# Will this change to a Trainium2 kernel pass its check?

The kernel runs 3 model parts in a row (gpt2xl, stablelm, starcoder3) on the 8 cores of one Trainium2 chip. It is written with Tile and Bass and kept as a source tree under src/, which a build step joins into one file. The check builds it, runs it in the instruction-level simulator with the race detector on, and compares the outputs with a reference. The source before the change passes.

## The change

~~~diff
--- a/src/common/consts.py
+++ b/src/common/consts.py
@@ -12,6 +12,10 @@
     g.affine_select(m.mask_kq, m.mask_kq, [[1, 128]], ALU.is_ge, NEVER, base=0, channel_multiplier=-1)
     g.memset(m.ones, 1.0)
     g.memset(m.minus_half, -0.5)
+    g.memset(m.V[:, :, :, 64:65], 1.0)
+    for t in m.KTr:
+        m.nc.scalar.copy(t[64:65, :, :].rearrange("p s t -> p (s t)").rearrange("p (n e) -> p n e", e=128),
+                         m.ones[64:65, :].unsqueeze(1).to_broadcast([1, 12, 128]))
 def rows(queue, stage, vector, at, n):
     full = n // 128
     queue.dma_start(stage[at:at + full, :], vector[0:full * 128].rearrange("(r c) -> r c", c=128))
--- a/src/common/lines.py
+++ b/src/common/lines.py
@@ -13,6 +13,10 @@
                 continue
             self.seen[mark[0].name] = mark[1]
             self.e.wait_ge(mark[0].sem, mark[1])
+    def mark(self):
+        return self, self.n, self.part
+    def settle(self):
+        self.wait(self.mark())
 class Section:
     def __init__(self, m, serial):
         self.m, self.ends, self.serial = m, {}, serial
--- a/src/gpt2xl/front.py
+++ b/src/gpt2xl/front.py
@@ -6,31 +6,32 @@
 def run(m):
     with section(m, "front") as s:
         x = [loads.x(m, s, b) for b in range(3)]
-        w = {n: loads.heads(m, s, dst, "w_" + n) for n, dst in (("v", m.wv), ("q", m.wq), ("k", m.wk))}
-        m.nc.vector.memset(m.KTr[0][64:65, :, :], 1.0)
-        m.nc.vector.memset(m.KTr[1][64:65, :, :], 1.0)
-        m.nc.vector.memset(m.V[:, :, :, 64:65], 1.0)
-        stage, bv = vectors.second(m, s)
-        centred, turned, x_free, xhat_free, used = {}, {}, {}, {}, 0
+        m.pid = m.nc.sync.partition_id()
+        w = {"V": loads.heads(m, s, m.wv, "w_v")}
+        stage, bv = vectors.of_heads(m, s)
+        w["Q"] = loads.heads(m, s, m.wq, "w_q")
+        centred, turned, x_free, xhat_free, used, cols = {}, {}, {}, {}, 0, None
         for step in ORDER:
             b = int(step[1])
             if step[0] == "C":
                 if b > 2:
                     x.append(loads.x(m, s, b, *x_free[b - 3]))
                 centred[b], x_free[b] = norm1.centre(m, s, b, x[b], (xhat_free.get(b - 2),))
+                if b == 0:
+                    w["K"] = loads.heads(m, s, m.wk, "w_k")
                 if b == 5:
+                    vectors.rest(m, s)
                     loads.big(m, s)
                 continue
             if step[0] == "T":
                 turned[b], xhat_free[b] = norm1.turn(m, s, b, centred[b])
                 continue
             bank, used = m.bank[4 + used % 4], used + 1
-            if step == "V0":
-                cols = consts.turned(m, s, m.stage1b, m.cols1, 26, 37, m.bank[7], stage)
             if step[0] == "V":
-                qkv.values(m, s, b, bank, w["v"], bv, *turned[b])
-            else:
-                ready = [mark for i in range(3) for mark in turned[3 * b + i]]
-                wt, dst, bias = (m.wq, m.QT, 52) if step[0] == "Q" else (m.wk, m.KTr, 54)
-                qkv.heads(m, s, wt, dst, bias, b, int(step[2]), bank, w[step[0].lower()], cols, *ready)
+                qkv.values(m, s, b, bank, w["V"], bv, *turned[b])
+                continue
+            cols = cols or consts.turned(m, s, m.stage1b, m.cols1, 26, 4, bank, stage)
+            ready = [mark for i in range(3) for mark in turned[3 * b + i]]
+            wt, dst, bias = (m.wq, m.QT, 26) if step[0] == "Q" else (m.wk, m.KTr, 28)
+            qkv.heads(m, s, wt, dst, bias, b, int(step[2]), bank, w[step[0]], cols, *ready)
 
--- a/src/gpt2xl/norm2.py
+++ b/src/gpt2xl/norm2.py
@@ -14,14 +14,15 @@
     pad = [m.pool.tick(m.nc.gpsimd.memset(t[64:128, 12, :], 0.0)) for t in m.h2own]
     s.last(m.pool, *m.h2own)
     tiles = [(128 * k, c.krows(k)) for k in range(c.KT)]
-    gains, biases = columns(m, 26, 39)
+    gains, biases = columns(m, 30, 43)
     for h, (lo, hi) in enumerate(c.HALVES):
         ps = flip.transposes(m, s, m.xhat2[lo:hi, :], tiles, banks[2 * h:2 * h + 2], 9, *ready)
         dst = lambda k, t=m.h2own[h]: t[0:c.krows(k), k, :]
         flip.scaled(m, s, ps, dst, gains, biases, *pad)
     return ready
 def with_bias(m, s, loaded, ready):
-    m.pool.wait(*loaded, *ready, (m.pool, m.pool.n, m.pool.part))
+    m.pool.settle()
+    m.pool.wait(*loaded, *ready)
     mark = m.pool.tick(m.nc.gpsimd.tensor_tensor(m.xres, m.xres, m.rowd, ALU.add))
     s.last(m.pool, m.xres, m.rowd)
     return mark
--- a/src/gpt2xl/plan.py
+++ b/src/gpt2xl/plan.py
@@ -29,7 +29,8 @@
     m.rowb = p("rowb", "D", 3200, [112, c.D])
     m.rowd = p("rowd", "G", 10752, [112, c.D])
     m.stage1 = p("stage1", "H", 0, [26, 128])
-    m.stage1b = p("stage1b", "H", 256, [37, 128])
+    m.stage1b = p("stage1b", "H", 256, [4, 128])
+    m.stage1c = p("stage1c", "H", 512, [33, 128])
     m.st = [p(f"st{i}", "K", at, [128, 4, 6], F32) for i, at in enumerate((2304, 2112))]
     m.mv = [p(f"mv{i}", "K", at, [128, 4], F32) for i, at in enumerate((2400, 2208))]
     m.mx = p("mx", "K", 1760, [128, 3, 2], F32)
--- a/src/gpt2xl/project.py
+++ b/src/gpt2xl/project.py
@@ -2,10 +2,13 @@
 from src.common import flip, gemm
 from src.gpt2xl import config as c
 ALU = mybir.AluOpType
-def residual(m, s, loaded):
+def residual(m, s, free, loaded):
     g = m.nc.gpsimd
+    m.pool.settle()
+    m.pool.wait(free)
     m.pool.wait(m.pool.tick(g.memset(m.xres[32:64, :], 0.0)), *loaded)
     for lo, hi in c.HALVES:
+        m.pool.settle()
         mark = m.pool.tick(g.tensor_tensor(m.xres[lo:hi, :], m.xown[lo:hi, :], m.rowb[lo:hi, :], ALU.add))
     s.last(m.pool, m.xres, m.xown, m.rowb)
     return mark
--- a/src/gpt2xl/up.py
+++ b/src/gpt2xl/up.py
@@ -2,13 +2,15 @@
 from src.common import gemm
 from src.gpt2xl import config as c
 ACT = mybir.ActivationFunctionType
-def run(m, s, half, banks):
+def run(m, s, half, banks, after_first=None):
     nc = m.nc
     for f in range(c.FT):
         r, bank = c.frows(f), banks[(c.FT * half + f) % len(banks)]
         ps = bank.f32[0:r, 0:c.HALF]
         pairs = [(m.wup[0:c.krows(k), k, 128 * f:128 * f + r], m.h2T[half][0:c.krows(k), :, k, :]) for k in range(c.KT)]
         read = gemm.chain(m, s, ps, bank, pairs)
+        if after_first and not f:
+            after_first(read)
         m.act.wait(read)
         dst = m.hid[half][0:r, f, :].rearrange("p (b o a) -> p o b a", b=3, o=8)
         mark = m.act.tick(nc.scalar.activation(dst, ps.rearrange("p (o b a) -> p o b a", o=8, b=3), ACT.Gelu_apprx_tanh,
--- a/src/gpt2xl/vectors.py
+++ b/src/gpt2xl/vectors.py
@@ -3,23 +3,30 @@
 from src.gpt2xl import config as c
 def first(m):
     m.nc.vector.memset(m.stage1, 0.0)
+    m.nc.vector.memset(m.stage1c, 0.0)
     for n, name in enumerate(("g_a", "b_a")):
         rows(m.nc.scalar, m.stage1, m.ins["gpt2xl_" + name], 13 * n, c.D)
 def heads(m, name, v):
-    at = 26 + 2 * name
+    at = 2 * name
     own = lambda lo, n: v[bass.ds(m.pid * 192 + lo, n)][None, :]
     return [(m.stage1b[at:at + 1, :], own(0, 128)), (m.stage1b[at + 1:at + 2, 0:64], own(128, 64)), (m.stage1b[at + 1:at + 2, 64:128], v[1536:1600][None, :])]
-def second(m, s):
+def of_heads(m, s):
     i = m.ins
-    mark = m.dve.tick(m.nc.vector.memset(m.stage1b, 0.0))
-    s.last(m.dve, m.stage1b)
-    parts = heads(m, 0, i["gpt2xl_b_q"]) + heads(m, 1, i["gpt2xl_b_k"])
-    parts += row_parts(m.stage1b, i["gpt2xl_g_m"], 0, c.D) + row_parts(m.stage1b, i["gpt2xl_b_m"], 13, c.D)
-    parts += row_parts(m.stage1b, i["gpt2xl_b_up"], 30, c.FF)
-    stage = m.stream.load(s, m.stage1b, parts, mark)
+    stage = m.stream.load(s, m.stage1b, heads(m, 0, i["gpt2xl_b_q"]) + heads(m, 1, i["gpt2xl_b_k"]))
     v = i["gpt2xl_b_v"]
     bv = m.stream.load(s, m.bv, [(m.bv[:, 0:192], v[bass.ds(m.pid * 192, 192)][None, :]), (m.bv[:, 192:256], v[1536:1600][None, :])])
     return stage, bv
+def rest(m, s):
+    i, parts = m.ins, []
+    for name, at, n in (("g_m", 0, c.D), ("b_m", 13, c.D), ("b_up", 26, c.FF)):
+        parts += row_parts(m.stage1c, i["gpt2xl_" + name], at, n)
+    m.stream.load(s, m.stage1c, parts)
+    parts = []
+    for name, at, n in (("stablelm_g_m", 0, 2048), ("stablelm_b_m", 16, 2048), ("starcoder3_g_a", 32, 3072), ("starcoder3_b_a", 56, 3072)):
+        parts += row_parts(m.stage2, i[name], at, n)
+    m.stream.load(s, m.stage2, parts)
+    for dst, name in ((m.cosb, "cos"), (m.sinb, "sin")):
+        m.stream.load(s, dst, [(dst, i["starcoder3_" + name][0:1, :].to_broadcast([72, 64]))])
 def row_parts(stage, v, at, n):
     full = n // 128
     parts = [(stage[at:at + full, :], v[0:full * 128].rearrange("(r c) -> r c", c=128))]
--- a/src/main.py
+++ b/src/main.py
@@ -17,7 +17,7 @@
     }
 def tile_stack_gpt2xl_stablelm_starcoder3_kernel(tc, ins, outs):
     nc = tc.nc
-    m = SimpleNamespace(tc=tc, nc=nc, outs=[o[:, :] for o in outs], arena=Arena(nc), pid=nc.partition_id())
+    m = SimpleNamespace(tc=tc, nc=nc, outs=[o[:, :] for o in outs], arena=Arena(nc), pid=None)
     m.ins = {k: v[tuple(slice(None) for _ in v.shape)] for k, v in ins.items()}
     m.bank = m.arena.bank
     tables.place(m)
--- a/src/schedule.py
+++ b/src/schedule.py
@@ -19,27 +19,27 @@
     for dst, name in names:
         m.stream.load(s, dst, tiled(dst, m.ins[name]), *after)
 def prologue(m):
+    vectors.first(m)
     consts.make(m)
-    vectors.first(m)
+    scratch = m.mixT.rearrange("p k t -> p (k t)")
+    consts.pick(m, scratch[:, 0:128].rearrange("p (r a) -> p r a", r=8))
+    constants3.pick8(m, scratch[0:64, 128:192].rearrange("p (r a) -> p r a", r=8))
+    constants3.make(m)
     consts.columns(m, m.stage1, m.cols1, 26, 0)
-def constants(m):
-    consts.pick(m, m.mixT.rearrange("p k t -> p (k t)")[:, 0:128].rearrange("p (r a) -> p r a", r=8))
-    constants3.pick8(m, m.mixT.rearrange("p k t -> p (k t)")[0:64, 128:192].rearrange("p (r a) -> p r a", r=8))
-    constants3.make(m)
-    for a, name, d in ((0, "stablelm_g_m", 2048), (16, "stablelm_b_m", 2048), (32, "starcoder3_g_a", 3072), (56, "starcoder3_b_a", 3072)):
-        consts.rows(m.nc.scalar, m.stage2, m.ins[name], a, d)
-    consts.columns(m, m.stage2, m.cols2, 80, 1)
 def gpt2xl_attention(m):
     front.run(m)
-    constants(m)
     with section(m, "own") as s:
         rows = loads.owned(m, s)
         keys3.load(m, s, m.Kn, "k_past")
+        weights(m, s, [(m.wg, "stablelm_w_gate"), (m.wu, "stablelm_w_up")])
         for t in (m.mixown, m.mix24):
             m.pool.tick(m.nc.gpsimd.memset(t[32:64, :, :], 0.0))
         s.last(m.pool, m.mixown, m.mix24)
-        project.residual(m, s, rows)
-        weights(m, s, [(m.wg, "stablelm_w_gate"), (m.wu, "stablelm_w_up")])
+        m.pool.settle()
+        constants3.signed_sine(m, s)
+        staged = consts.turned(m, s, m.stage1c, m.cols1, 30, 33, m.bank[6])
+        consts.turned(m, s, m.stage2, m.cols2, 0, 80, m.bank[7])
+        project.residual(m, s, staged, rows)
     state = ({}, {}, {})
     attention.run_a(m, state)
     exchanges.scatter_mix(m, 0)
@@ -54,13 +54,10 @@
     exchanges.gather_h2(m)
     with section(m, "keys") as s:
         keys3.turn(m, s, m.bank[2:6])
-    for h in range(2):
-        with section(m, f"up{h}") as s:
-            if h:
-                weights(m, s, [(m.wd2, "stablelm_w_down")])
-            read = up.run(m, s, h, m.bank[0:4])
-            if h:
-                keys3.load(m, s, m.V3, "v_past", read)
+    with section(m, "up0") as s:
+        up.run(m, s, 0, m.bank[0:4], lambda mark: (weights(m, s, [(m.wd2, "stablelm_w_down")], mark), keys3.load(m, s, m.V3, "v_past")))
+    with section(m, "up1") as s:
+        up.run(m, s, 1, m.bank[0:4])
 def block(m, b, banks, before=None):
     with section(m, f"down{b}") as s:
         if before:
@@ -80,24 +77,24 @@
         enter2.turn(m, s, centred[0], m.bank[4])
     enter2.gather(m)
     enter3.gather_residual(m)
+    exchanges.gather_y0(m, 0)
     block(m, 5, m.bank[5:8] + m.bank[0:1])
 def stablelm(m):
     with section(m, "hidden_a") as s:
-        for f in range(2):
-            hidden2.run(m, s, f, m.bank[1 + 2 * f:3 + 2 * f])
-        weights(m, s, [(m.w3[:, :, 0:384], "starcoder3_w_q")])
+        for f in range(4):
+            hidden2.run(m, s, f, m.bank[1 + 2 * (f % 2):3 + 2 * (f % 2)])
+            if not f:
+                after = m.pe.mark()
+                weights(m, s, [(m.w3[:, :, 0:384], "starcoder3_w_q"), (m.w3[:, :, 384:416], "starcoder3_w_k"), (m.w3[:, :, 416:448], "starcoder3_w_v")], after)
+                m.stream.load(s, m.b3, [(m.b3[:, a:a + n], m.ins["starcoder3_" + name][None, :]) for a, name, n in ((0, "b_q", 384), (384, "b_k", 32), (416, "b_v", 32))])
+                m.stream.load(s, m.bo3, [(m.bo3, m.ins["starcoder3_b_o"][None, :])])
     with section(m, "finish_b") as s:
         finish.run(m, s, 1, m.bank[5:8], c1.CHUNKS)
-    exchanges.gather_y0(m, 0)
     exchanges.gather_y0(m, 1)
     with section(m, "hidden_b") as s:
-        weights(m, s, [(m.w3[:, :, 384:416], "starcoder3_w_k"), (m.w3[:, :, 416:448], "starcoder3_w_v")])
-        for f in range(2, c2.FT):
-            read = hidden2.run(m, s, f, m.bank[1 + 2 * (f % 2):3 + 2 * (f % 2)])
+        for f in range(4, c2.FT):
+            hidden2.run(m, s, f, m.bank[1 + 2 * (f % 2):3 + 2 * (f % 2)])
         down2.pad(m, s)
-        weights(m, s, [(m.wo3, "starcoder3_w_o")], read)
-        m.stream.load(s, m.b3, [(m.b3[:, a:a + n], m.ins["starcoder3_" + name][None, :]) for a, name, n in ((0, "b_q", 384), (384, "b_k", 32), (416, "b_v", 32))])
-        m.stream.load(s, m.bo3, [(m.bo3, m.ins["starcoder3_b_o"][None, :])])
     with section(m, "down2_0") as s:
         down2.run(m, s, 0, m.bank[4:8])
     enter3.gather_parts(m)
@@ -107,10 +104,12 @@
 def starcoder3(m):
     with section(m, "enter3") as s:
         mark = enter3.rows(m, s, m.bank[4:8])
+        weights(m, s, [(m.wo3, "starcoder3_w_o")], mark)
         ready = enter3.centre(m, s, mark)
         h3 = enter3.turn(m, s, ready, m.bank[0])
         project3.run(m, s, h3, m.bank[1])
     project3.scatter(m)
+    m.nc.sync.dma_start(m.outs[0], m.y0all, max_dma_last_dim=1600)
     with section(m, "finish2") as s:
         down2.finish(m, s, m.bank[2:6])
     down2.output(m)
@@ -131,6 +130,5 @@
     gpt2xl_middle(m)
     gpt2xl_down(m)
     stablelm(m)
-    m.nc.sync.dma_start(m.outs[0], m.y0all)
     starcoder3(m)
 
--- a/src/stablelm/plan.py
+++ b/src/stablelm/plan.py
@@ -7,9 +7,9 @@
     m.wd2 = p("wd2", "A", 0, [128, c.FT, c.D])
     m.xhatl = p("xhatl", "F", 4096, [32, c.D])
     m.h1own = [p(f"h1own{j}", "F", 8192 + 512 * j, [128, c.KT, 16]) for j in range(2)]
-    m.h1T = p("h1T", "E", 0, [128, 16, 256])
+    m.h1T = p("h1T", "B", 0, [128, 16, 256])
     m.gained = p("gained", "F", 0, [128, 2, 256], F32)
-    m.part2 = [p(f"part2{j}", "E", 8448 + 4096 * j, [128, c.D]) for j in range(2)]
+    m.part2 = [p(f"part2{j}", "B", 8448 + 4096 * j, [128, c.D]) for j in range(2)]
     m.hid2 = p("hid2", "G", 0, [128, c.FT, c.T])
     m.silu = [p(f"silu{i}", "G", 2304 + 768 * i, [128, c.T], F32) for i in range(2)]
     m.recv2 = [p(f"recv2{j}", "F", 9600 + 4096 * j, [128, c.D]) for j in range(2)]
--- a/src/starcoder3/constants.py
+++ b/src/starcoder3/constants.py
@@ -2,12 +2,13 @@
 from src.common.consts import NEVER
 ALU = mybir.AluOpType
 AX = mybir.AxisListType
+def signed_sine(m, s):
+    g = m.nc.gpsimd
+    m.pool.wait(m.pool.tick(g.tensor_scalar(m.ss[:, 0, :], m.sinb, -1.0, None, ALU.mult)))
+    m.pool.tick(g.tensor_copy(m.ss[:, 1, :], m.sinb))
+    s.last(m.pool, m.ss, m.sinb)
 def make(m):
-    nc, i = m.nc, m.ins
-    for dst, name in ((m.cosb, "cos"), (m.sinb, "sin")):
-        nc.scalar.dma_start(dst, i["starcoder3_" + name][0:1, :].to_broadcast([72, 64]))
-    nc.gpsimd.tensor_scalar(m.ss[:, 0, :], m.sinb, -1.0, None, ALU.mult)
-    nc.gpsimd.tensor_copy(m.ss[:, 1, :], m.sinb)
+    nc = m.nc
     nc.gpsimd.memset(m.mask3, 0.0)
     nc.gpsimd.affine_select(m.mask3, m.mask3, [[0, 2], [-1, 3], [0, 12]], ALU.is_equal, NEVER, base=0, channel_multiplier=1)
 def pick8(m, stage):
--- a/src/starcoder3/plan.py
+++ b/src/starcoder3/plan.py
@@ -4,7 +4,7 @@
     p = m.arena.place
     m.KT3 = p("KT3", "A", 24576, [128, c.PAIRS, c.NJ, 128])
     m.Kn = p("Kn", "E", 0, [128, c.PAIRS, c.NJ, 128])
-    m.V3 = p("V3", "B", 0, [128, c.PAIRS, c.NJ, 128])
+    m.V3 = p("V3", "E", 0, [128, c.PAIRS, c.NJ, 128])
     m.y0odd = p("y0odd", "B", 16896, [64, 1600])
     m.w3 = p("w3", "B", 20800, [128, c.KT, 448])
     m.wo3 = p("wo3", "C", 0, [128, c.KT, 384])
@@ -16,22 +16,22 @@
     m.x3own = p("x3own", "D", 1024, [24, 384])
     m.mixc = p("mixc", "D", 18432, [128, 24, 24])
     m.h3T = p("h3T", "G", 8192, [128, c.KT, 24])
-    m.q3 = p("q3", "E", 0, [24, 448], F32)
-    m.q72 = p("q72", "E", 1792, [72, 128], F32)
-    m.kn = p("kn", "E", 2304, [3, 256], F32)
-    m.vn = p("vn", "E", 3328, [3, 256], F32)
-    m.vnb = p("vnb", "E", 4352, [3, 256])
-    m.turn = [p(f"turn{i}", "E", 4864 + 512 * i, [72, 128], F32) for i in range(2)]
+    m.q3 = p("q3", "B", 0, [24, 448], F32)
+    m.q72 = p("q72", "B", 1792, [72, 128], F32)
+    m.kn = p("kn", "B", 2304, [3, 256], F32)
+    m.vn = p("vn", "B", 3328, [3, 256], F32)
+    m.vnb = p("vnb", "B", 4352, [3, 256])
+    m.turn = [p(f"turn{i}", "B", 4864 + 512 * i, [72, 128], F32) for i in range(2)]
     m.turn += [p(f"turn{i}", "D", i * 1024, [3, 256], F32) for i in (2, 3)]
-    m.qr = p("qr", "E", 5888, [72, 128])
-    m.kr = p("kr", "E", 6144, [3, 256])
-    m.qT3 = p("qT3", "E", 6656, [128, 72])
-    m.kT3 = p("kT3", "E", 6816, [128, 2, 3])
-    m.mx3 = [p(f"mx3{i}", "E", 6848 + 160 * i, [128, 72]) for i in range(3)]
-    m.snb = p("snb", "E", 7328, [3, 72])
-    m.diag = p("diag", "E", 7488, [72, 72])
-    m.neg72 = p("neg72", "E", 7648, [72, 1], F32)
-    m.bo3 = p("bo3", "E", 7680, [1, 384])
+    m.qr = p("qr", "B", 5888, [72, 128])
+    m.kr = p("kr", "B", 6144, [3, 256])
+    m.qT3 = p("qT3", "B", 6656, [128, 72])
+    m.kT3 = p("kT3", "B", 6816, [128, 2, 3])
+    m.mx3 = [p(f"mx3{i}", "B", 6848 + 160 * i, [128, 72]) for i in range(3)]
+    m.snb = p("snb", "B", 7328, [3, 72])
+    m.diag = p("diag", "B", 7488, [72, 72])
+    m.neg72 = p("neg72", "B", 7648, [72, 1], F32)
+    m.bo3 = p("bo3", "B", 7680, [1, 384])
     m.P3 = p("P3", "G", 0, [128, c.NJ, c.NS])
     m.pnew = p("pnew", "G", 1600, [3, 72])
     m.mixT3 = p("mixT3", "G", 1792, [128, 72])
~~~

## Review

The diff adds mark and settle to a class in src/common/lines.py, and residual and with_bias now lean on settle for their order on the pool. Does settle really wait for the newest ticked instruction of its own engine?

~~~text
$ cat -n src/common/lines.py | sed -n '1,75p'
1	from contextlib import contextmanager
2	class Line:
3	    def __init__(self, m, name, engine, step=1):
4	        self.name, self.e, self.sem, self.step = name, engine, m.tc.alloc_semaphore("line_" + name), step
5	        self.n, self.seen, self.part = 0, {}, None
6	    def tick(self, inst):
7	        inst.then_inc(self.sem, self.step)
8	        self.n += self.step
9	        return self, self.n, self.part
10	    def wait(self, *marks):
11	        for mark in marks:
12	            if mark is None or mark[2] != self.part or self.seen.get(mark[0].name, 0) >= mark[1]:
13	                continue
14	            self.seen[mark[0].name] = mark[1]
15	            self.e.wait_ge(mark[0].sem, mark[1])
16	class Section:
17	    def __init__(self, m, serial):
18	        self.m, self.ends, self.serial = m, {}, serial
19	    def last(self, line, *tensors):
20	        for t in tensors:
21	            name = t.tensor.name
22	            self.ends.setdefault(name, [self.m.arena.whole[name], {}])[1][line.name] = (line, line.n)
23	    def fill(self, done):
24	        for t, by in self.ends.values():
25	            for line, n in by.values():
26	                done.setdefault((line.sem, n), []).append(t)
27	        for line in self.m.lines:
28	            if line.n:
29	                done.setdefault((line.sem, line.n), [])
30	@contextmanager
31	def section(m, name):
32	    done, s = {}, Section(m, m.sections)
33	    m.sections += 1
34	    for line in m.lines:
35	        line.n, line.seen, line.part = 0, {}, s.serial
36	    with m.tc.tile_critical(name=name, done=done):
37	        yield s
38	        s.fill(done)
39	def make(m):
40	    nc = m.nc
41	    m.sections = 0
42	    m.pe, m.act, m.dve, m.pool, m.sp = (
43	        Line(m, n, e) for n, e in (("pe", nc.tensor), ("act", nc.scalar), ("dve", nc.vector), ("pool", nc.gpsimd), ("sp", nc.sync)))
44	    m.lines = [m.pe, m.act, m.dve, m.pool, m.sp]
~~~

Yes: settle waits on the engine's own semaphore at its present n, and wait drops marks of another section or already seen (src/common/lines.py:10-15). The diff passes the result of a new call of consts.turned to residual as free, and the call in front now has the count 4 in place of 37. What does turned in src/common/consts.py do with stage, columns and bank, and which mark does it return?

~~~text
$ cat -n src/common/consts.py | sed -n '1,70p'
1	from concourse import mybir
2	from src.common.arena import BF16, F32
3	ALU = mybir.AluOpType
4	NEVER = -1e30
5	def make(m):
6	    g = m.nc.gpsimd
7	    g.memset(m.ident, 1.0)
8	    g.affine_select(m.ident, m.ident, [[-1, 128]], ALU.is_equal, 0.0, base=0, channel_multiplier=1)
9	    g.memset(m.mask_qk, 0.0)
10	    g.affine_select(m.mask_qk, m.mask_qk, [[-1, 128]], ALU.is_ge, NEVER, base=0, channel_multiplier=1)
11	    g.memset(m.mask_kq, 0.0)
12	    g.affine_select(m.mask_kq, m.mask_kq, [[1, 128]], ALU.is_ge, NEVER, base=0, channel_multiplier=-1)
13	    g.memset(m.ones, 1.0)
14	    g.memset(m.minus_half, -0.5)
15	def rows(queue, stage, vector, at, n):
16	    full = n // 128
17	    queue.dma_start(stage[at:at + full, :], vector[0:full * 128].rearrange("(r c) -> r c", c=128))
18	    if n % 128:
19	        queue.dma_start(stage[at + full:at + full + 1, 0:n % 128], vector[full * 128:n][None, :])
20	def columns(m, stage, cols, n, bank):
21	    nc = m.nc
22	    nc.tensor.transpose(m.bank[bank].bf16[:, 0:n], stage[0:n, :], m.ident[0:n, 0:n])
23	    nc.vector.tensor_copy(cols[:, 0:n], m.bank[bank].bf16[:, 0:n])
24	def turned(m, s, stage, cols, at, n, bank, *ready):
25	    ps = bank.bf16[:, 0:n]
26	    m.pe.wait(*ready, *bank.freed)
27	    m.dve.wait(m.pe.tick(m.nc.tensor.transpose(ps, stage[0:n, :], m.ident[0:n, 0:n])))
28	    mark = m.dve.tick(m.nc.vector.tensor_copy(cols[:, at:at + n], ps))
29	    bank.freed = (mark,)
30	    s.last(m.pe, stage, m.ident, bank.f32)
31	    s.last(m.dve, cols, bank.f32)
32	    return mark
33	def pick(m, stage):
34	    nc = m.nc
35	    nc.gpsimd.memset(stage, 1.0)
36	    nc.gpsimd.affine_select(stage, stage, [[-16, 8], [-1, 16]], ALU.is_equal, 0.0, base=0, channel_multiplier=1)
37	    nc.vector.memset(m.pick, 0.0)
38	    nc.vector.tensor_reduce(m.pick[:, 32:48], stage.rearrange("p r a -> p a r"), mybir.AxisListType.X, ALU.max)
~~~

turned returns the one mark of its dve copy and waits on pe only for ready and bank.freed (src/common/consts.py:24-32), so residual gets a single mark as free. The diff also makes m.pid a value of the sync engine, set inside the front section. Which lines read pid, and where do stream and load come from?

~~~text
$ grep -rnE 'pid\b|m\.stream =|class |def load|def wait|xres\b|rowb|xown|rowd' src
src/main.py:20:    m = SimpleNamespace(tc=tc, nc=nc, outs=[o[:, :] for o in outs], arena=Arena(nc), pid=nc.partition_id())
src/main.py:29:        m.stream = Stream(m)
src/starcoder3/enter.py:36:    m.stream.load(s, m.x3own, [(m.x3own, m.x3[:, bass.ds(m.pid * 384, 384)])], whole, reads=(m.x3,))
src/starcoder3/keys.py:3:def load(m, s, dst, name, *after):
src/schedule.py:38:        for t in (m.mixown, m.mix24):
src/schedule.py:40:        s.last(m.pool, m.mixown, m.mix24)
src/schedule.py:50:        rowd = loads.bias_down(m, s)
src/schedule.py:53:        norm2.with_bias(m, s, (rowd,), ready)
src/common/arena.py:16:class Bank:
src/common/arena.py:21:class Arena:
src/common/lines.py:2:class Line:
src/common/lines.py:10:    def wait(self, *marks):
src/common/lines.py:16:class Section:
src/common/stream.py:3:class Stream:
src/common/stream.py:8:    def load(self, s, dst, parts, *after, reads=()):
src/build.py:43:class Module:
src/build.py:112:            self.edit(n.lineno, line.index(n.name.encode(), line.index(b"class " if isinstance(n, ast.ClassDef) else b"def ", n.col_offset) + 4), n.name, self.prefix + n.name)
src/build.py:158:def load(name):
src/gpt2xl/norm2.py:11:    ready = [norm.centred(m, s, line, m.xhat2[:, a:b], m.xres[:, a:b], mv, mark)
src/gpt2xl/norm2.py:25:    mark = m.pool.tick(m.nc.gpsimd.tensor_tensor(m.xres, m.xres, m.rowd, ALU.add))
src/gpt2xl/norm2.py:26:    s.last(m.pool, m.xres, m.rowd)
src/gpt2xl/project.py:7:    m.pool.wait(m.pool.tick(g.memset(m.xres[32:64, :], 0.0)), *loaded)
src/gpt2xl/project.py:9:        mark = m.pool.tick(g.tensor_tensor(m.xres[lo:hi, :], m.xown[lo:hi, :], m.rowb[lo:hi, :], ALU.add))
src/gpt2xl/project.py:10:    s.last(m.pool, m.xres, m.xown, m.rowb)
src/gpt2xl/project.py:14:    flat = m.mixown.rearrange("p r f -> p (r f)")
src/gpt2xl/project.py:30:        mark = m.dve.tick(nc.vector.tensor_tensor(m.xres[:, a:a + size], ps, m.xres[:, a:a + size], ALU.add))
src/gpt2xl/project.py:34:        mark = m.dve.tick(nc.vector.bn_stats(m.st[0][0:112, n, :], m.xres[:, a:a + size]))
src/gpt2xl/project.py:35:    s.last(m.dve, m.xres, m.st[0])
src/gpt2xl/exchanges.py:5:    with exchange.opened(m, [m.mixown, m.mix24], sems=2) as cc:
src/gpt2xl/exchanges.py:6:        exchange.scatter(m, cc, 0, m.mixown[lo:hi, :, :], m.mix[half][:, :, 0:192], "R (S a) i f -> S (i a) R f")
src/gpt2xl/plan.py:13:    m.mixown = p("mixown", "F", 0, [112, 8, 192])
src/gpt2xl/plan.py:24:    m.xres = p("xres", "H", 0, [112, c.D], F32)
src/gpt2xl/plan.py:28:    m.xown = p("xown", "D", 0, [112, c.D])
src/gpt2xl/plan.py:29:    m.rowb = p("rowb", "D", 3200, [112, c.D])
src/gpt2xl/plan.py:30:    m.rowd = p("rowd", "G", 10752, [112, c.D])
src/gpt2xl/vectors.py:10:    own = lambda lo, n: v[bass.ds(m.pid * 192 + lo, n)][None, :]
src/gpt2xl/vectors.py:21:    bv = m.stream.load(s, m.bv, [(m.bv[:, 0:192], v[bass.ds(m.pid * 192, 192)][None, :]), (m.bv[:, 192:256], v[1536:1600][None, :])])
src/gpt2xl/finish.py:12:        mark = m.dve.tick(m.nc.vector.tensor_tensor(m.y0[lo:hi, a:a + size], ps, m.xres[lo:hi, a:a + size], ALU.add))
src/gpt2xl/finish.py:14:        s.last(m.dve, bank.f32, m.xres, m.y0)
src/gpt2xl/loads.py:8:    return m.stream.load(s, dst, tiled(dst[:, :, 0:192], w[:, bass.ds(m.pid * 192, 192)]) + tiled(dst[:, :, 192:256], w[:, 1536:1600]))
(43 lines in all)
~~~

Among the lines printed (the listing is cut), pid is read at src/starcoder3/enter.py:36, src/gpt2xl/vectors.py:10 and 21 and src/gpt2xl/loads.py:8, each in a list given to m.stream.load. src/gpt2xl/plan.py:24 puts xres at H 0, where the diff puts stage1c at H 512, so residual overwrites what turned reads. How does the arena in src/common/arena.py place and track tiles that share bytes?

~~~text
$ cat -n src/common/arena.py | sed -n '1,60p'
1	from concourse import mybir
2	BF16, F32 = mybir.dt.bfloat16, mybir.dt.float32
3	P = 128
4	SLAB = 212_800
5	ZONE = dict(
6	    A=0,
7	    B=41_600,
8	    C=84_800,
9	    D=129_856,
10	    E=149_824,
11	    F=166_720,
12	    G=186_688,
13	    H=202_112,
14	    K=208_512,
15	)
16	class Bank:
17	    def __init__(self, nc, n):
18	        self.f32 = nc.alloc_psum_tensor(f"bank{n}", [P, 512], F32)[:]
19	        self.bf16 = self.f32.bitcast(BF16)
20	        self.freed = ()
21	class Arena:
22	    def __init__(self, nc):
23	        self.nc = nc
24	        self.base = (nc.sbuf_base + 31) // 32 * 32
25	        self.slab = nc.alloc_sbuf_tensor("slab", [P, SLAB], mybir.dt.uint8)
26	        self.bank = [Bank(nc, n) for n in range(8)]
27	        self.whole = {b.f32.tensor.name: b.f32 for b in self.bank}
28	    def place(self, name, zone, at, shape, dtype=BF16):
29	        size = 4 if dtype == F32 else 2
30	        for n in shape[1:]:
31	            size *= n
32	        start = ZONE[zone] + at
33	        assert start % 32 == 0 and start + size <= SLAB, (name, start, size)
34	        t = self.nc.alloc_sbuf_tensor_at(name, list(shape), dtype, offset=self.base + start)[:]
35	        self.whole[t.tensor.name] = t
36	        return t
~~~

The same grep names Stream at src/common/stream.py:3 with load at line 8, the one path by which pid and the new staging loads run. Which engine issues these transfers, which semaphore counts them, how many may be outstanding, and which marks does load wait on before a tile is overwritten?

~~~text
$ cat -n src/common/stream.py | sed -n '1,50p'
1	from src.common.lines import Line
2	RING = 8
3	class Stream:
4	    def __init__(self, m):
5	        self.m, self.n = m, 0
6	        self.slots = [Line(m, f"load{i}", None, step=16) for i in range(RING)]
7	        m.lines += self.slots
8	    def load(self, s, dst, parts, *after, reads=()):
9	        slot = self.slots[self.n % RING]
10	        self.n += 1
11	        if slot.n:
12	            self.m.sp.wait((slot, slot.n, slot.part))
13	        self.m.sp.wait(*after)
14	        for to, src in parts:
15	            mark = slot.tick(self.m.nc.sync.dma_start(to, src))
16	        s.last(slot, dst, *reads)
17	        return mark
18	def tiled(dst, src):
19	    n, rest = divmod(src.shape[0], 128)
20	    parts = [(dst[:, 0:n, :], src[0:n * 128, :].rearrange("(k p) n -> p k n", p=128))]
21	    return parts + ([(dst[0:rest, n, :], src[n * 128:, :])] if rest else [])
~~~

Tiles are placed at fixed byte offsets with no check of sharing (src/common/arena.py:28-36); sync issues the loads and waits for its ring slot and given marks (src/common/stream.py:8-17). Hazards: xres over stage1c; bo3 (B 7680, 768 bytes) over the last 512 bytes of h1T (B 0, 8192 bytes), now loaded after f 0; V3 over Kn; prologue ones; pid on sync. What does the source around schedule's stablelm hunk order?

~~~text
$ cat -n src/schedule.py | sed -n '44,112p'
44	    attention.run_a(m, state)
45	    exchanges.scatter_mix(m, 0)
46	    attention.run_b(m, state)
47	    exchanges.scatter_mix(m, 1)
48	def gpt2xl_middle(m):
49	    with section(m, "project") as s:
50	        rowd = loads.bias_down(m, s)
51	        mark = project.multiply(m, s, project.turned(m, s, m.bank[0:2]), m.bank[2:6])
52	        ready = norm2.run(m, s, mark, m.bank[6:8] + m.bank[0:2])
53	        norm2.with_bias(m, s, (rowd,), ready)
54	    exchanges.gather_h2(m)
55	    with section(m, "keys") as s:
56	        keys3.turn(m, s, m.bank[2:6])
57	    for h in range(2):
58	        with section(m, f"up{h}") as s:
59	            if h:
60	                weights(m, s, [(m.wd2, "stablelm_w_down")])
61	            read = up.run(m, s, h, m.bank[0:4])
62	            if h:
63	                keys3.load(m, s, m.V3, "v_past", read)
64	def block(m, b, banks, before=None):
65	    with section(m, f"down{b}") as s:
66	        if before:
67	            before(s)
68	        down.run(m, s, b, banks)
69	    exchanges.scatter_part(m, b)
70	def gpt2xl_down(m):
71	    low, high = m.bank[0:4], m.bank[4:8]
72	    for b in range(4):
73	        block(m, b, (high, low)[b % 2])
74	    centred = {}
75	    def sums(s):
76	        mark = finish.run(m, s, 0, high, c2.STATS, enter2.statistics(m, s))
77	        centred[0] = enter2.centre(m, s, mark)
78	    block(m, 4, low, sums)
79	    with section(m, "turn2") as s:
80	        enter2.turn(m, s, centred[0], m.bank[4])
81	    enter2.gather(m)
82	    enter3.gather_residual(m)
83	    block(m, 5, m.bank[5:8] + m.bank[0:1])
84	def stablelm(m):
85	    with section(m, "hidden_a") as s:
86	        for f in range(2):
87	            hidden2.run(m, s, f, m.bank[1 + 2 * f:3 + 2 * f])
88	        weights(m, s, [(m.w3[:, :, 0:384], "starcoder3_w_q")])
89	    with section(m, "finish_b") as s:
90	        finish.run(m, s, 1, m.bank[5:8], c1.CHUNKS)
91	    exchanges.gather_y0(m, 0)
92	    exchanges.gather_y0(m, 1)
93	    with section(m, "hidden_b") as s:
94	        weights(m, s, [(m.w3[:, :, 384:416], "starcoder3_w_k"), (m.w3[:, :, 416:448], "starcoder3_w_v")])
95	        for f in range(2, c2.FT):
96	            read = hidden2.run(m, s, f, m.bank[1 + 2 * (f % 2):3 + 2 * (f % 2)])
97	        down2.pad(m, s)
98	        weights(m, s, [(m.wo3, "starcoder3_w_o")], read)
99	        m.stream.load(s, m.b3, [(m.b3[:, a:a + n], m.ins["starcoder3_" + name][None, :]) for a, name, n in ((0, "b_q", 384), (384, "b_k", 32), (416, "b_v", 32))])
100	        m.stream.load(s, m.bo3, [(m.bo3, m.ins["starcoder3_b_o"][None, :])])
101	    with section(m, "down2_0") as s:
102	        down2.run(m, s, 0, m.bank[4:8])
103	    enter3.gather_parts(m)
104	    with section(m, "down2_1") as s:
105	        down2.run(m, s, 1, m.bank[0:4])
106	    down2.scatter(m)
107	def starcoder3(m):
108	    with section(m, "enter3") as s:
109	        mark = enter3.rows(m, s, m.bank[4:8])
110	        ready = enter3.centre(m, s, mark)
111	        h3 = enter3.turn(m, s, ready, m.bank[0])
112	        project3.run(m, s, h3, m.bank[1])
~~~

Of the hazards just named, bo3 inside h1T is decided by who reads and writes each tile, and V3 over Kn by who reads Kn before the new V3 load. Which lines in src touch h1T, bo3, Kn, V3, y0odd, part2, w3 and b3?

~~~text
$ grep -rnE 'h1T|m\.bo3|m\.Kn|m\.V3|y0odd|part2|m\.b3|m\.w3\b|"b3"|m\.wd2|m\.hid2' src
src/starcoder3/output.py:12:    pairs = [(m.mixc[:, h, :], m.wo3[:, h, :]) for h in range(24)] + [(m.ones[0:1, 0:24], m.bo3)]
src/starcoder3/values.py:17:            nc.tensor.matmul(out[:, cols], m.V3[:, a, j, :], m.P3[:, j, cols], start=j == 0, stop=False)
src/starcoder3/values.py:23:    s.last(m.pe, m.V3, m.vnb, mix.f32)
src/starcoder3/project.py:5:    pairs = [(m.h3T[:, k, :], m.w3[:, k, :]) for k in range(c.KT)] + [(m.ones[0:1, 0:24], m.b3)]
src/starcoder3/plan.py:6:    m.Kn = p("Kn", "E", 0, [128, c.PAIRS, c.NJ, 128])
src/starcoder3/plan.py:7:    m.V3 = p("V3", "B", 0, [128, c.PAIRS, c.NJ, 128])
src/starcoder3/plan.py:8:    m.y0odd = p("y0odd", "B", 16896, [64, 1600])
src/starcoder3/plan.py:9:    m.w3 = p("w3", "B", 20800, [128, c.KT, 448])
src/starcoder3/plan.py:34:    m.bo3 = p("bo3", "E", 7680, [1, 384])
src/starcoder3/plan.py:40:    m.b3 = p("b3", "F", 17792, [1, 448])
src/starcoder3/enter.py:7:        exchange.gather(m, cc, 0, m.p16, m.part2[0][1:33:2, :], "R p n -> S (R p) n")
src/starcoder3/enter.py:8:        exchange.gather(m, cc, 1, m.p8, m.part2[0][33:49:2, :], "R p n -> S (R p) n")
src/starcoder3/enter.py:10:    with exchange.opened(m, [m.y0odd]) as cc:
src/starcoder3/enter.py:11:        exchange.gather(m, cc, 0, m.y0odd, m.y0[1:16:2, :], "R p n -> S (R p) n")
src/starcoder3/enter.py:20:        mark = m.dve.tick(nc.vector.tensor_tensor(m.x3[:, a:a + cut], ps[:, 0:cut], m.y0odd[0:24, a:a + cut], ALU.add))
src/starcoder3/enter.py:22:            mark = m.dve.tick(nc.vector.tensor_tensor(m.x3[:, a + cut:a + 512], ps[:, cut:512], m.y0odd[0:24, 0:512 - cut], ALU.add))
src/starcoder3/enter.py:24:        s.last(m.dve, bank.f32, m.y0odd)
src/starcoder3/keys.py:8:    flat, out = (t.rearrange("p a j e -> p (a j) e") for t in (m.Kn, m.KT3))
src/starcoder3/keys.py:15:        s.last(m.pe, bank.f32, m.Kn, m.ident)
src/schedule.py:37:        keys3.load(m, s, m.Kn, "k_past")
src/schedule.py:60:                weights(m, s, [(m.wd2, "stablelm_w_down")])
src/schedule.py:63:                keys3.load(m, s, m.V3, "v_past", read)
src/schedule.py:88:        weights(m, s, [(m.w3[:, :, 0:384], "starcoder3_w_q")])
src/schedule.py:94:        weights(m, s, [(m.w3[:, :, 384:416], "starcoder3_w_k"), (m.w3[:, :, 416:448], "starcoder3_w_v")])
src/schedule.py:99:        m.stream.load(s, m.b3, [(m.b3[:, a:a + n], m.ins["starcoder3_" + name][None, :]) for a, name, n in ((0, "b_q", 384), (384, "b_k", 32), (416, "b_v", 32))])
src/schedule.py:100:        m.stream.load(s, m.bo3, [(m.bo3, m.ins["starcoder3_b_o"][None, :])])
src/stablelm/down.py:9:        pairs = [(m.hid2[0:c.frows(f), f, 128 * j:128 * j + n], m.wd2[0:c.frows(f), f, a:a + size]) for f in range(c.FT)]
src/stablelm/down.py:11:        flip.copied(m, s, (m.dve, m.act)[i % 2], m.part2[j][0:n, a:a + size], ps, mark, bank)
src/stablelm/down.py:13:    m.pool.tick(m.nc.gpsimd.memset(m.part2[1][64:128, :], 0.0))
src/stablelm/down.py:14:    s.last(m.pool, m.part2[1])
src/stablelm/down.py:18:            exchange.scatter(m, cc, j, m.recv2[j], m.part2[j], "R (S a) n -> S (R a) n")
src/stablelm/plan.py:7:    m.wd2 = p("wd2", "A", 0, [128, c.FT, c.D])
src/stablelm/plan.py:10:    m.h1T = p("h1T", "E", 0, [128, 16, 256])
src/stablelm/plan.py:12:    m.part2 = [p(f"part2{j}", "E", 8448 + 4096 * j, [128, c.D]) for j in range(2)]
src/stablelm/plan.py:13:    m.hid2 = p("hid2", "G", 0, [128, c.FT, c.T])
src/stablelm/enter.py:37:    with exchange.opened(m, [m.h1T], sems=2) as cc:
src/stablelm/enter.py:39:            exchange.gather(m, cc, j, m.h1T[:, 8 * j:8 * j + 8, :], m.h1own[j].rearrange("p k a -> p (k a)"), "R p f -> S p R f")
src/stablelm/hidden.py:9:        pairs = [(w[:, k, 128 * f:128 * f + r], m.h1T[:, 0:12, 16 * k:16 * k + 16]) for k in range(c.KT)]
src/stablelm/hidden.py:15:    d = m.dve.tick(nc.vector.tensor_tensor(m.hid2[0:r, f, :], tmp, out[1][0], ALU.mult))
src/stablelm/hidden.py:18:    s.last(m.dve, banks[1].f32, m.silu[f % 2], m.hid2)
~~~

hidden2 reads places 0 to 11 of h1T's middle axis, 512 bytes each, so bytes up to 6144 (src/stablelm/hidden.py:9), below bo3 at 7680; that reader is safe. V3 goes over Kn, whose use by pe is recorded at src/starcoder3/keys.py:15. Which gpt2xl tiles in src/gpt2xl/plan.py lie in zones A, B, E, H and K under V3, wd2, h1T, the prologue's ones and the new stages?

~~~text
$ cat -n src/gpt2xl/plan.py | sed -n '1,60p'
1	from src.common.arena import F32
2	from src.gpt2xl import config as c
3	def place(m):
4	    p = m.arena.place
5	    m.hT = [p(f"hT{h}", "D", h * 9984, [128, c.KT, c.HALF]) for h in range(2)]
6	    m.h2T = [p(f"h2T{h}", "D", h * 9984, [128, 8, c.KT, 48]) for h in range(2)]
7	    m.recv = [p(f"recv{b}", "D", b * 3200, [128, c.D]) for b in range(c.BLOCKS)]
8	    m.wq, m.wk, m.wv = (p(f"w{n}", "E", 6656 * i, [128, c.KT, 256]) for i, n in enumerate("qkv"))
9	    m.xt = [p(f"xt{i}", "F", 3072 + 3200 * i, [128, c.D]) for i in range(3)]
10	    m.xhat = [p(f"xhat{i}", "F", 12672 + 3200 * i, [128, c.D]) for i in range(2)]
11	    m.PT = [p(f"PT{i}", "F", 7680 + 4608 * i, [128, 6, c.HALF]) for i in range(2)]
12	    m.mix = [p(f"mix{h}", "F", 16896 + 1536 * h, [128, 3, 256]) for h in range(2)]
13	    m.mixown = p("mixown", "F", 0, [112, 8, 192])
14	    m.mix24 = p("mix24", "F", 3072, [112, 8, 64])
15	    m.mixT = p("mixT", "F", 4096, [128, c.KT, 112])
16	    m.xhat2 = p("xhat2", "F", 7680, [112, c.D])
17	    m.h2own = [p(f"h2own{h}", "F", 10880 + 1248 * h, [128, c.KT, 48]) for h in range(2)]
18	    m.part = [p(f"part{b}", "F", 3200 * b, [128, c.D]) for b in range(c.BLOCKS)]
19	    m.QT = [p(f"QT{h}", "G", 3072 * h, [65, c.SLOTS, c.HALF]) for h in range(2)]
20	    m.KTr = [p(f"KTr{h}", "G", 6144 + 3072 * h, [65, c.SLOTS, c.HALF]) for h in range(2)]
21	    m.V = p("V", "G", 12288, [128, c.BLOCKS, c.SLOTS, 65])
22	    m.hid = [p(f"hid{h}", "G", 5376 * h, [128, c.FT, c.HALF]) for h in range(2)]
23	    m.y0 = p("y0own", "G", 10752, [112, c.D])
24	    m.xres = p("xres", "H", 0, [112, c.D], F32)
25	    m.wo = p("wo", "A", 0, [128, c.KT, c.D])
26	    m.wup = p("wup", "B", 0, [128, c.KT, c.FF])
27	    m.wdn = p("wdn", "B", 20800, [128, c.FT, c.D])
28	    m.xown = p("xown", "D", 0, [112, c.D])
29	    m.rowb = p("rowb", "D", 3200, [112, c.D])
30	    m.rowd = p("rowd", "G", 10752, [112, c.D])
31	    m.stage1 = p("stage1", "H", 0, [26, 128])
32	    m.stage1b = p("stage1b", "H", 256, [37, 128])
33	    m.st = [p(f"st{i}", "K", at, [128, 4, 6], F32) for i, at in enumerate((2304, 2112))]
34	    m.mv = [p(f"mv{i}", "K", at, [128, 4], F32) for i, at in enumerate((2400, 2208))]
35	    m.mx = p("mx", "K", 1760, [128, 3, 2], F32)
36	    m.negm = p("negm", "K", 2432, [128, c.SLOTS, c.BLOCKS])
37	    m.rinv = [p(f"rinv{i}", "K", at, [128, 3], F32) for i, at in enumerate((2496, 2240))]
38	    m.bv = p("bv", "K", 2528, [1, 256])
~~~

Zones for gpt2xl are now known: wup fills B 0, wo A 0, stage1, stage1b and stage1c sit under xres in H. Still open are y0all, whose gather_y0(0) moves before block 5 and whose output moves past enter3, and stage2, cosb, sinb, ss. Where do these lie, which other stablelm and starcoder3 tiles share their zones, and who uses y0all and stage2?

~~~text
$ grep -rnE 'y0all|stage2|"(cosb|sinb|ss|cols1|cols2|pick8|ones)"|p\(f?"(x3|x3own|p16|p8|recv3|mixc|h3T|wo3|P3|KT3|wg|wu|xhatl|gained|recv2|xhat3|part3|own3|b3|mask3)[^"]*"|p\("[a-z0-9]+", "[CDH]"|, "E", (0|[1-9][0-9]{4})' src
src/starcoder3/plan.py:5:    m.KT3 = p("KT3", "A", 24576, [128, c.PAIRS, c.NJ, 128])
src/starcoder3/plan.py:6:    m.Kn = p("Kn", "E", 0, [128, c.PAIRS, c.NJ, 128])
src/starcoder3/plan.py:10:    m.wo3 = p("wo3", "C", 0, [128, c.KT, 384])
src/starcoder3/plan.py:11:    m.p16 = p("p16", "D", 0, [128, 2048])
src/starcoder3/plan.py:12:    m.p8 = p("p8", "D", 4096, [64, 2048])
src/starcoder3/plan.py:13:    m.x3 = p("x3", "D", 8192, [24, c.D])
src/starcoder3/plan.py:14:    m.xhat3 = p("xhat3", "D", 14336, [24, 2048])
src/starcoder3/plan.py:15:    m.y3 = p("y3", "D", 0, [24, 384])
src/starcoder3/plan.py:16:    m.x3own = p("x3own", "D", 1024, [24, 384])
src/starcoder3/plan.py:17:    m.mixc = p("mixc", "D", 18432, [128, 24, 24])
src/starcoder3/plan.py:18:    m.h3T = p("h3T", "G", 8192, [128, c.KT, 24])
src/starcoder3/plan.py:19:    m.q3 = p("q3", "E", 0, [24, 448], F32)
src/starcoder3/plan.py:35:    m.P3 = p("P3", "G", 0, [128, c.NJ, c.NS])
src/starcoder3/plan.py:40:    m.b3 = p("b3", "F", 17792, [1, 448])
src/starcoder3/plan.py:41:    m.gained3 = p("gained3", "D", 4096, [128, c.KT, 24], F32)
src/starcoder3/plan.py:43:    m.cosb = p("cosb", "K", 3040, [72, 64])
src/starcoder3/plan.py:44:    m.sinb = p("sinb", "K", 3168, [72, 64])
src/starcoder3/plan.py:45:    m.ss = p("ss", "K", 3296, [72, 2, 64], F32)
src/starcoder3/plan.py:47:    m.pick8 = p("pick8", "K", 3808, [64, 24])
src/starcoder3/plan.py:48:    m.mask3 = p("mask3", "K", 3872, [3, 2, 3, 12])
src/schedule.py:30:        consts.rows(m.nc.scalar, m.stage2, m.ins[name], a, d)
src/schedule.py:31:    consts.columns(m, m.stage2, m.cols2, 80, 1)
src/schedule.py:134:    m.nc.sync.dma_start(m.outs[0], m.y0all)
src/common/tables.py:7:    m.ones = p("ones", "K", 768, [128, 128])
src/common/tables.py:8:    m.cols1 = p("cols1", "K", 1024, [128, 64], F32)
src/common/tables.py:9:    m.cols2 = p("cols2", "K", 1280, [128, 80], F32)
src/common/tables.py:12:    m.stage2 = p("stage2", "K", 4032, [80, 128])
src/common/tables.py:14:    for name, shape in (("y0all", [768, 1600]), ("y1all", [256, 2048]), ("y2all", [24, 3072])):
src/gpt2xl/exchanges.py:18:    with exchange.opened(m, [m.y0all]) as cc:
src/gpt2xl/exchanges.py:19:        exchange.gather(m, cc, 0, m.y0all[384 * half:384 * half + 384, :], m.y0[lo:hi, :], "R (i a) n -> S (i R a) n", i=3)
src/gpt2xl/plan.py:24:    m.xres = p("xres", "H", 0, [112, c.D], F32)
src/gpt2xl/plan.py:26:    m.wup = p("wup", "B", 0, [128, c.KT, c.FF])
src/gpt2xl/plan.py:28:    m.xown = p("xown", "D", 0, [112, c.D])
src/gpt2xl/plan.py:29:    m.rowb = p("rowb", "D", 3200, [112, c.D])
src/gpt2xl/plan.py:31:    m.stage1 = p("stage1", "H", 0, [26, 128])
src/gpt2xl/plan.py:32:    m.stage1b = p("stage1b", "H", 256, [37, 128])
src/stablelm/plan.py:5:    m.wg = p("wg", "C", 0, [128, c.KT, c.FF])
src/stablelm/plan.py:6:    m.wu = p("wu", "C", 22528, [128, c.KT, c.FF])
src/stablelm/plan.py:8:    m.xhatl = p("xhatl", "F", 4096, [32, c.D])
src/stablelm/plan.py:10:    m.h1T = p("h1T", "E", 0, [128, 16, 256])
(42 lines in all)
~~~

y0all is among the tensors at src/common/tables.py:14 and its gather is src/gpt2xl/exchanges.py:18-19; stage2 at K 4032 lies clear of xres. New hazard: b3 (F 17792) lies in part5 (F 16000, 3200 bytes), scattered just before hidden_a. Which semaphores do exchanges use?

~~~text
$ grep -rnE 'sems|then_inc|wait_ge|alloc_semaphore|sem_clear|tile_critical|def (opened|gather|scatter)|done=|remote|cc\.|collective|yield|max_dma_last_dim' src
src/starcoder3/values.py:25:def gather(m):
src/starcoder3/project.py:8:def scatter(m):
src/starcoder3/project.py:9:    with exchange.opened(m, [m.q72, m.kn, m.vn], sems=3) as cc:
src/starcoder3/enter.py:5:def gather_parts(m):
src/starcoder3/enter.py:6:    with exchange.opened(m, [m.p16, m.p8], sems=2) as cc:
src/starcoder3/enter.py:9:def gather_residual(m):
src/common/lines.py:4:        self.name, self.e, self.sem, self.step = name, engine, m.tc.alloc_semaphore("line_" + name), step
src/common/lines.py:7:        inst.then_inc(self.sem, self.step)
src/common/lines.py:15:            self.e.wait_ge(mark[0].sem, mark[1])
src/common/lines.py:36:    with m.tc.tile_critical(name=name, done=done):
src/common/lines.py:37:        yield s
src/common/exchange.py:2:def opened(m, outs, sems=1):
src/common/exchange.py:3:    return m.tc.collective(replica_groups=CHIP, sems=sems, shared_outs=outs)
src/common/exchange.py:4:def gather(m, cc, slot, out, src, pattern, **sizes):
src/common/exchange.py:5:    inc = cc.remote_dma_broadcast_einops(out, src, remote_sem=cc.sems[slot], repeat=pattern, sizes=sizes)
src/common/exchange.py:6:    cc.wait_inc(cc.sems[slot], inc, acquire=[out])
src/common/exchange.py:7:def scatter(m, cc, slot, out, src, pattern, **sizes):
src/common/exchange.py:8:    inc = cc.remote_dma_broadcast_einops(out, src, remote_sem=cc.sems[slot], rearrange=pattern, sizes=sizes)
src/common/exchange.py:9:    cc.wait_inc(cc.sems[slot], inc, acquire=[out])
src/gpt2xl/exchanges.py:3:def scatter_mix(m, half):
src/gpt2xl/exchanges.py:5:    with exchange.opened(m, [m.mixown, m.mix24], sems=2) as cc:
src/gpt2xl/exchanges.py:8:def gather_h2(m):
src/gpt2xl/exchanges.py:9:    with exchange.opened(m, m.h2T, sems=2) as cc:
src/gpt2xl/exchanges.py:13:def scatter_part(m, b):
src/gpt2xl/exchanges.py:16:def gather_y0(m, half):
src/stablelm/down.py:15:def scatter(m):
src/stablelm/down.py:16:    with exchange.opened(m, m.recv2, sems=2) as cc:
src/stablelm/enter.py:36:def gather(m):
src/stablelm/enter.py:37:    with exchange.opened(m, [m.h1T], sems=2) as cc:
~~~

Exchanges all go through tc.collective with cc.sems and acquire, and sections through tc.tile_critical (src/common/exchange.py:3-9, src/common/lines.py:36); those lines show neither the clearing of semaphores nor which engines wait. Where in the library are collective, tile_critical, partition_id and the max_dma_last_dim argument defined?

~~~text
$ grep -rnE 'def (tile_critical|collective|partition_id|_partition_id|_tile_critical|dma_start|free_register|release_register)\b|max_dma_last_dim: |max_dma_last_dim=|done: |\bdone\[|done\.items|_critical_(enter|exit)|critical_section' lib/concourse
(library or docs, not printed)
~~~

The grep pointed to lib/concourse/tile_rust.pyi:849 for tile_critical and to lib/concourse/bass_primitives_rust.pyi:388 and 401-410, where an engine has partition_id and dma_start takes max_dma_last_dim. b3 over part5 and the prologue's raw writes now hang on the entry rule. Do the pages in docs say that a critical section waits, by byte overlap, on earlier users of the memory it touches?

~~~text
$ grep -rnE 'tile_critical|critical section|[Cc]ritical sections|overlap.*(byte|memory|tensor|address)|alloc_sbuf_tensor_at' docs
(library or docs, not printed)
~~~

For sections with done=, docs/trainium-docs/programming-models/02-tile.md:154 counts two tensors as aliases when alloc_sbuf_tensor_at laid them on common bytes under different names (not through a hand-built SBTensorHandle), and has Tile order their accesses outside bodies and at the edges of bodies; by line 118 Tile puts no waits between the instructions of one body. So b3 over part5 is covered at entry, and the order among a body's own instructions is left to the kernel. The bodies of hidden.py and qkv were not read.

## Verdict

1. The change moves constants into the prologue and stages, and h1T, part2, V3 and starcoder3's scratch between zones B and E; it advances loads and gather_y0(0).
2. xres (H 0, src/gpt2xl/plan.py:24) covers stage1c (H 512). turned returns its dve copy's mark after the pe read (src/common/consts.py:26-32); residual waits on it before the memset, and settle orders pool's writes. Closed.
3. with_bias waits on the same marks, settle first. Closed.
4. bo3 (B 7680) shares bytes with h1T, but hidden2 reads places 0 to 11 of 512 bytes, ending at 6144 (src/stablelm/hidden.py:9). Closed inside the body.
5. b3 over part5, w3 over wdn, V3 over Kn: earlier users stand outside the body, and with done= Tile orders such differently named aliases at its edges (02-tile.md:154). The old wait after hidden2 is not needed for these.
6. pid is used only in m.stream.load, issued by sync (src/common/stream.py:15). Closed.
7. y0all is listed apart at src/common/tables.py:14, likely in DRAM, so its later output should lose nothing.
8. Open: silu reuse in hidden_a, collective semaphores after the earlier gather, and remaining E tiles were not read. Marks and bank.freed likely cover the first. The heaviest risk, item 2, comes out ordered, so passing is likely.

Forecast: passes.

## The check

~~~text
tile_stack_gpt2xl_stablelm_starcoder3.py: 41 modules, 1320 lines
Relative error of output 0 in the simulator: 3.959e-03
Relative error of output 1 in the simulator: 5.571e-03
Relative error of output 2 in the simulator: 6.178e-03
1 passed
~~~

## What the pass rests on

The check passed, so item 2 held in the run, though a pass does not say why. In residual the wait on free is the one mark between the pe read of stage1c and pool's memset of xres on the same bytes. Does the kernel fail once that wait alone is gone?

In residual, the pool's wait on free guards the bytes of stage1c at H 512, which lie inside xres at H 0. The mark is that of the dve copy made after the pe transpose has read all 33 rows of stage1c. Between the instructions of one section's body Tile adds no waits, and settle covers pool's own instructions. Without this wait the memset of xres rows 32 to 63 touches row 32 of stage1c with no order against the transpose, so the race detector should report a data race between pool's write and the read by pe.

~~~diff
--- a/src/gpt2xl/project.py
+++ b/src/gpt2xl/project.py
@@ -5,7 +5,6 @@
 def residual(m, s, free, loaded):
     g = m.nc.gpsimd
     m.pool.settle()
-    m.pool.wait(free)
     m.pool.wait(m.pool.tick(g.memset(m.xres[32:64, :], 0.0)), *loaded)
     for lo, hi in c.HALVES:
         m.pool.settle()
~~~

The build likely succeeds, and the run likely stops with RaceCondition between the memset of xres by pool and the transpose of stage1c by pe; a conflicting read of stage1c is the second possibility.

~~~text
tile_stack_gpt2xl_stablelm_starcoder3.py: 41 modules, 1319 lines
E   concourse.bass_interp.WorkerRaceCondition: Worker process crashed during simulation: 1 (exit code 1), 2 (exit code 1), 3 (exit code 1), 4 (exit code 1), 5 (exit code 1), 6 (exit code 1), 7 (exit code 1), 8 (exit code 1)
E   Worker 1 raised bass_rust.RaceCondition: Single-core race (core 0)
E   WRITE(timed_kernel/xres_145) without proper synchronization with prior op READ(timed_kernel/stage1c_154) which is PE instruction #270, but this WRITE is only synchronized with PE instructions through #269.
E   Prior Instruction I-950 :  PE Matmult wait:S[line_pe]>=27 out=[dt.bfloat16@bank6_set:[[1024, 128], [1, 33]]] in=[dt.bfloat16@timed_kernel/ident_94_set:[[128, 33], [1, 33]], dt.bfloat16@timed_kernel/stage1c_154_set:[[128, 33], [1, 128]]] start_tensor_calc=True stop_tensor_calc=True is_transpose=True tile_size=(64, 128) tile_position=(0, 0)  update:S[line_pe]++1 layer=timed_kernel
E   Current Instruction I-957 :  PL Memset wait:S[PE_88]>=1 out=[dt.float32@timed_kernel/xres_145_set+51200:[[1600, 32], [1, 1600]]] mode=Const constant=0  update:S[line_pool]++1 layer=timed_kernel
E   Prior READ AP: PhysicalAccessPattern(ap=[[128, 33], [1, 128]], offset=0, dtype=dt.bfloat16, dynamic_ap_info=None, memref='timed_kernel/stage1c_154', memsetref='timed_kernel/stage1c_154_set', shape_register=None, bass_ap=None)
E   Current WRITE AP: PhysicalAccessPattern(ap=[[1600, 32], [1, 1600]], offset=51200, dtype=dt.float32, dynamic_ap_info=None, memref='timed_kernel/xres_145', memsetref='timed_kernel/xres_145_set', shape_register=None, bass_ap=None)
E   Shadow view of prior READ:399
E   Shadow view of current WRITE:533
E   Prior Instruction Traceback:
E     File "test_sim_stack_gpt2xl_stablelm_starcoder3.py", line 1161, in test_tile_stack_gpt2xl_stablelm_starcoder3
E       _rtest()
E     File "test_sim_stack_gpt2xl_stablelm_starcoder3.py", line 867, in test_tile_stack_gpt2xl_stablelm_starcoder3
E       _ret = tile_stack_gpt2xl_stablelm_starcoder3_kernel(tc, ins, outs)
E     File "src/main.py:30, in tile_stack_gpt2xl_stablelm_starcoder3_kernel
E       schedule__run(m)
E     File "src/schedule.py:129, in schedule__run
E       schedule__gpt2xl_attention(m)
E     File "src/schedule.py:40, in schedule__gpt2xl_attention
E       staged = common_consts__turned(m, s, m.stage1c, m.cols1, 30, 33, m.bank[6])
E     File "src/common/consts.py:31, in common_consts__turned
E       m.dve.wait(m.pe.tick(m.nc.tensor.transpose(ps, stage[0:n, :], m.ident[0:n, 0:n])))
E   Current Instruction Traceback:
E     File "test_sim_stack_gpt2xl_stablelm_starcoder3.py", line 1161, in test_tile_stack_gpt2xl_stablelm_starcoder3
E       _rtest()
E     File "test_sim_stack_gpt2xl_stablelm_starcoder3.py", line 867, in test_tile_stack_gpt2xl_stablelm_starcoder3
E       _ret = tile_stack_gpt2xl_stablelm_starcoder3_kernel(tc, ins, outs)
E     File "src/main.py:30, in tile_stack_gpt2xl_stablelm_starcoder3_kernel
E       schedule__run(m)
E     File "src/schedule.py:129, in schedule__run
E       schedule__gpt2xl_attention(m)
E     File "src/schedule.py:42, in schedule__gpt2xl_attention
E       gpt2xl_project__residual(m, s, staged, rows)
E     File "src/gpt2xl/project.py:8, in gpt2xl_project__residual
E       m.pool.wait(m.pool.tick(g.memset(m.xres[32:64, :], 0.0)), *loaded)
E   caused by RuntimeError: in instruction I-957: OpDebugInfo(OpDebugInfoData { op_name: None, tensorizer_id: None, filename: Some("tile_stack_gpt2xl_stablelm_starcoder3.py"), lineno: Some(613), bass_funcname: Some("gpt2xl_project__residual"), kernel_name: Some("test_tile_stack_gpt2xl_stablelm_starcoder3:timed_kernel"), 
E   (The other workers' errors are in this exception's `raised`, and on stderr.)
1 failed
~~~

## Why

In src/gpt2xl/plan.py, stage1c (H 512) lies inside xres (H 0), and the "own" section now uses both. turned in src/common/consts.py makes dve wait for the tick of pe's transpose of stage1c and returns the mark of dve's copy. In src/gpt2xl/project.py, residual has pool wait on that mark before its memset of xres rows 32 to 63, which share bytes with stage1c's row 32. The changed kernel passed; with that wait alone removed, worker 1 raised RaceCondition: the memset was synchronized with pe through #269, and the transpose is #270. The runs do not isolate the other overlaps or the earlier gather_y0.

In these two runs, with read and overwrite of shared bytes on different engines in one section, the overwrite held behind a wait on a mark that followed the read, and raced without it.

Read before the verdict: src/common/lines.py:1-75, src/common/consts.py:1-70, src/common/arena.py:1-60, src/common/stream.py:1-50, src/schedule.py:44-112, src/gpt2xl/plan.py:1-60.
